# Will this change to a Trainium2 kernel pass its check?

The kernel runs 3 model parts in a row (vitl, musicgen, llama1b) on the 8 cores of one Trainium2 chip. It is written with Tile and Bass and kept as a source tree under src/, which a build step joins into one file. The check builds it, runs it in the instruction-level simulator with the race detector on, and compares the outputs with a reference. The source before the change passes.

## The change

~~~diff
--- a/src/common/consts.py
+++ b/src/common/consts.py
@@ -33,8 +33,10 @@
     for name in ("picks", "pick16", "odd", "own"):
         t = v.memset(c[name][:], 0.0)
     t.then_inc(s.dve, 1)
-    v.wait_ge(s.dve, n.dve + 2)
-    v.wait_ge(s.gp, n.gp + 2)
+    return n._replace(gp=n.gp + 3, dve=n.dve + 2)
+def build_picks(k, n):
+    nc, c, s = k.nc, k.sb, k.s
+    v = nc.vector
     with nc.allow_low_precision("sums of one 1 and zeros"):
         for i in range(NT):
             v.reduce_sum(c["picks"][:, i, J * i : J * i + J], c["ident"][:].rearrange("p (r j) -> p j r", j=J), axis=AX.X)
@@ -43,5 +45,5 @@
         src = c["ident"][:, 64 * h : 64 * h + 32].rearrange("p (i j o) -> p i j o", i=2, o=2)[:, :, :, 1]
         t = v.tensor_copy(c["odd"][:, h, :16].rearrange("p (i j) -> p i j", j=8), src)
     t.then_inc(s.dve, 1)
-    return n._replace(gp=n.gp + 3, dve=n.dve + 3)
+    return n._replace(dve=n.dve + 1)
 
--- a/src/common/mlp.py
+++ b/src/common/mlp.py
@@ -5,7 +5,7 @@
 DOWN = (7, 1, 2, 3, 4, 5)
 def up(k, n, w, first, parts, piece, leave):
     nc, sb, s = k.nc, k.sb, k.s
-    warm.idle(k, 14)
+    warm.idle(k, 8)
     nc.tensor.wait_ge(s.dve, n.dve)
     for a in range(2):
         slot = (piece + a) % AG_SLOTS
@@ -26,17 +26,24 @@
     nc, sb, s = k.nc, k.sb, k.s
     for load in range(first, first + parts):
         nc.tensor.wait_ge(s.load[load % RING], 16 * (load // RING + 1))
-    nc.tensor.wait_ge(*hidden)
     if tell:
         nc.gpsimd.wait_ge(s.pe, n.pe)
         exchange.tell(k, s.ag_free, release=[sb[f"ag{piece_in % AG_SLOTS}"][:], sb[f"ag{(piece_in + 1) % AG_SLOTS}"][:]])
         n = n._replace(tx=n.tx + 1)
+    def product(i, h, m):
+        return nc.tensor.matmul(k.ps[:, DOWN[2 * i + h], :], lhsT=sb["hid"][:, m, 128 * i : 128 * i + 128], rhs=sb[w][:, m, HALF * h : HALF * h + HALF], start=m == 0, stop=m == 3)
+    for h in range(2):
+        for m in range(3):
+            if h == 0:
+                nc.tensor.wait_ge(*hidden(m))
+            product(0, h, m)
+    nc.tensor.wait_ge(*hidden(3))
     for i in range(NT):
         for h in range(2):
+            for m in range(3 if i == 0 else 0, 4):
+                t = product(i, h, m)
+            t.then_inc(s.pe, 1)
             bank = k.ps[:, DOWN[2 * i + h], :]
-            for m in range(4):
-                t = nc.tensor.matmul(bank, lhsT=sb["hid"][:, m, 128 * i : 128 * i + 128], rhs=sb[w][:, m, HALF * h : HALF * h + HALF], start=m == 0, stop=m == 3)
-            t.then_inc(s.pe, 1)
             engine, copy, sem = (nc.vector, nc.vector.tensor_copy, s.dve) if h == 0 else (nc.scalar, nc.scalar.copy, s.act)
             engine.wait_ge(s.pe, n.pe + 2 * i + h + 1)
             copy(sb["part"][:, i, HALF * h : HALF * h + HALF], bank).then_inc(sem, 1)
@@ -47,7 +54,7 @@
             nc.gpsimd.wait_ge(s.rs_free, 16 * ((piece + i) // RS_SLOTS))
         exchange.scatter(k, sb[f"rs{slot}"][:], sb["part"][:, i, :], s.rs[slot], "R (S j) c -> S (R j) c")
     nc.tensor.wait_ge(s.dve, n.dve + 1)
-    warm.idle(k, 12)
+    warm.idle(k, 6)
     return n._replace(pe=n.pe + 6, act=n.act + 3, dve=n.dve + 3, tx=n.tx + 3)
 def collect(k, n, piece, tell):
     nc, sb, s = k.nc, k.sb, k.s
--- a/src/common/norm_rows.py
+++ b/src/common/norm_rows.py
@@ -29,7 +29,7 @@
     nc.gpsimd.tensor_tensor(mv[low, 3:4], mv[low, 2:3], sb["neghalf"][low, :], ALU.pow).then_inc(s.gp, 1)
     for a in range(2):
         nc.tensor.matmul(k.ps[:, 1 + a, 0:256], lhsT=shift, rhs=sb["sel8"][:, 2 * a : 2 * a + 2, :, :].rearrange("q k n l -> q (k n l)"), start=True, stop=False)
-    warm.idle(k, 9)
+    warm.idle(k, 6)
     nc.tensor.wait_ge(s.dve, n.dve + 7)
     for a in range(2):
         for b in range(2):
--- a/src/common/qkv.py
+++ b/src/common/qkv.py
@@ -1,6 +1,6 @@
 from src.common.sems import RING
 from src.common.shapes import ACT, ALU, KT, T, natural
-def run(k, n, w, first, rhs, order, when, bias=None):
+def run(k, n, w, first, rhs, order, when, banks, bias=None):
     nc, sb, s = k.nc, k.sb, k.s
     for j, name in enumerate(w):
         nc.tensor.wait_ge(s.load[(first + j) % RING], 16 * ((first + j) // RING + 1))
@@ -8,7 +8,7 @@
             if j == 0:
                 for sem, value in when.get(kk, ()):
                     nc.tensor.wait_ge(sem, value)
-            src, acc = rhs(kk), k.ps[:, 4 + j, :T]
+            src, acc = rhs(kk), k.ps[:, banks[j], :T]
             if len(src.shape) > 2:
                 acc = natural(acc)
             t = nc.tensor.matmul(acc, lhsT=sb[name][:, kk, :], rhs=src, start=a == 0, stop=a == KT - 1)
@@ -23,10 +23,10 @@
     nc.scalar.wait_ge(s.pe, n.pe + 1)
     for h in range(2):
         H = slice(64 * h, 64 * h + 64)
-        leave("act", sb["q2"][H, h, :], k.ps[H, 4, :T], 0, H).then_inc(s.act, 1)
+        leave("act", sb["q2"][H, h, :], k.ps[H, banks[0], :T], 0, H).then_inc(s.act, 1)
     nc.vector.wait_ge(s.pe, n.pe + 2)
-    leave("dve", sb["kT"][:], k.ps[:, 5, :T], 1, slice(0, 128)).then_inc(s.dve, 1)
+    leave("dve", sb["kT"][:], k.ps[:, banks[1], :T], 1, slice(0, 128)).then_inc(s.dve, 1)
     nc.scalar.wait_ge(s.pe, n.pe + 3)
-    leave("act", sb["vT"][:], k.ps[:, 6, :T], 2, slice(0, 128)).then_inc(s.act, 1)
+    leave("act", sb["vT"][:], k.ps[:, banks[2], :T], 2, slice(0, 128)).then_inc(s.act, 1)
     return n._replace(pe=n.pe + 3, act=n.act + 3, dve=n.dve + 1)
 
--- a/src/llama1b/config.py
+++ b/src/llama1b/config.py
@@ -1,5 +1,5 @@
 EPS = 1e-6
-GATE, UP, DOWN = 28, 32, 36
+GATE, UP, DOWN = 36, 44, 52
 VEC = 4
 SLOTS, OUT = 128, 96
 CHUNKS = 4
--- a/src/llama1b/down.py
+++ b/src/llama1b/down.py
@@ -9,7 +9,7 @@
     slot = lambda c: sb[f"rs{cfg.REDUCE + c // 2}"][:, HALF * (c % 2) : HALF * (c % 2) + HALF]
     for c in range(cfg.CHUNKS):
         nc.tensor.matmul(k.ps[32 * c : 32 * c + 32, 0, :], lhsT=sb["odd"][:, c % 2, :], rhs=sb["y1"][:], start=True, stop=False)
-    for load in range(cfg.DOWN, cfg.DOWN + 4):
+    for load in range(cfg.DOWN, cfg.DOWN + 8):
         nc.tensor.wait_ge(s.load[load % RING], 16 * (load // RING + 1))
     nc.tensor.wait_ge(s.dve, n.dve)
     for c in range(cfg.CHUNKS):
--- a/src/llama1b/gate_up.py
+++ b/src/llama1b/gate_up.py
@@ -9,27 +9,25 @@
         engine.wait_ge(s.dve, n.dve)
         engine.tensor_tensor(sb[f"lh{half}"][:], sb["lhall"][:], g, ALU.mult).then_inc(sem, 1)
     slots = lambda t: t.rearrange("p r (i j) -> p i r j", i=2)
-    for m in range(8):
-        for up in range(2):
-            acc = k.ps[:, 3 + 2 * (m % 2) + up, 0:128]
-            if m == 0:
-                for load in range(cfg.UP if up else cfg.GATE, (cfg.UP if up else cfg.GATE) + 4):
+    acc = lambda up, m: k.ps[:, 3 + 2 * up + m % 2, 128 * (m // 2) : 128 * (m // 2) + 128]
+    for up, (w, first) in enumerate((("l_wgate", cfg.GATE), ("l_wup", cfg.UP))):
+        for m in range(8):
+            if m >= 2:
+                nc.tensor.wait_ge(*((s.dve, n.dve + m) if up else (s.act, n.act + m - 1)))
+            for kk in range(16):
+                if m == 0 and kk % 2 == 0:
+                    load = first + kk // 2
                     nc.tensor.wait_ge(s.load[load % RING], 16 * (load // RING + 1))
-            if m >= 2 and not up:
-                nc.tensor.wait_ge(s.dve, n.dve + m)
-            for kk in range(16):
                 if m == 0 and not up and kk % 8 == 0:
                     nc.tensor.wait_ge(*((s.gp, n.gp + 1) if kk else (s.dve, n.dve + 1)))
-                t = nc.tensor.matmul(acc.rearrange("p (i r j) -> p i r j", i=2, r=8), lhsT=sb["l_wup" if up else "l_wgate"][:, kk, 128 * m : 128 * m + 128],
+                t = nc.tensor.matmul(acc(up, m).rearrange("p (i r j) -> p i r j", i=2, r=8), lhsT=sb[w][:, kk, 128 * m : 128 * m + 128],
                                      rhs=slots(sb[f"lh{kk // 8}"][:, :, kk % 8, :]), start=kk == 0, stop=kk == 15)
             t.then_inc(s.pe, 1)
-        gate, up_acc = (k.ps[:, 3 + 2 * (m % 2) + up, 0:128] for up in range(2))
-        nc.scalar.wait_ge(s.pe, n.pe + 2 * m + 1)
-        if m >= 2:
-            nc.scalar.wait_ge(s.dve, n.dve + m)
-        nc.scalar.activation(sb["sl"][:, m % 2, :], gate, ACT.Silu).then_inc(s.act, 1)
-        nc.vector.wait_ge(s.pe, n.pe + 2 * m + 2)
+    for m in range(8):
+        nc.scalar.wait_ge(s.pe, n.pe + m + 1)
+        nc.scalar.activation(sb["sl"][:, m, :], acc(0, m), ACT.Silu).then_inc(s.act, 1)
+        nc.vector.wait_ge(s.pe, n.pe + 8 + m + 1)
         nc.vector.wait_ge(s.act, n.act + m + 1)
-        nc.vector.tensor_tensor(sb["hidT"][:, m, :], up_acc, sb["sl"][:, m % 2, :], ALU.mult).then_inc(s.dve, 1)
+        nc.vector.tensor_tensor(sb["hidT"][:, m, :], acc(1, m), sb["sl"][:, m, :], ALU.mult).then_inc(s.dve, 1)
     return n._replace(pe=n.pe + 16, act=n.act + 8, dve=n.dve + 9, gp=n.gp + 1)
 
--- a/src/llama1b/norm.py
+++ b/src/llama1b/norm.py
@@ -30,7 +30,7 @@
     v.tensor_copy(mv[up, 3:4], mv[low, 3:4]).then_inc(s.dve, 1)
     v.wait_ge(s.dve, n.dve + 6)
     v.tensor_scalar(sb["scale"][:, 0:32].rearrange("p (h t) -> p h t", h=2), sb["odd"][:, :, :16], mv[:, 3:4], None, ALU.mult).then_inc(s.dve, 1)
-    warm.idle(k, 10)
+    warm.idle(k, 6)
     nc.tensor.wait_ge(s.dve, n.dve + 7)
     for q in range(4):
         t = nc.tensor.matmul(k.ps[:, 1, 32 * q : 32 * q + 32], lhsT=y1[:, 128 * q : 128 * q + 128], rhs=sb["scale"][:, 0:32], start=True, stop=True)
--- a/src/llama1b/plan.py
+++ b/src/llama1b/plan.py
@@ -7,14 +7,14 @@
     "l_wgate": ([128, 16, 1024], BF, 0), "l_wup": ([128, 16, 1024], BF, 32 * KB), "l_wdn": ([128, 8, 2048], BF, 64 * KB)}
 FRONT, FRONT_END = arena.stack(plan.LAYERS, [
     ("lh", [128, KT, 16], BF), ("lhall", [128, CORES, KT, 16], BF), ("lh0", [128, CORES, KT, 16], BF), ("lh1", [128, CORES, KT, 16], BF),
-    ("sl", [128, 2, 128], BF), ("hidT", [128, 8, 128], BF), ("fin", [128, HALF], BF)])
+    ("sl", [128, 8, 128], BF), ("hidT", [128, 8, 128], BF), ("fin", [128, HALF], BF)])
 BACK, BACK_END = arena.stack(plan.TABLE["q2"][2], [("lpart", [128, 2048], BF), *((f"y2_{c}", [128, HALF], BF) for c in range(cfg.CHUNKS))])
 assert BACK_END <= plan.TABLE["rec"][2]
 GAIN, END = arena.stack(plan.LAYERS + 21 * KB, [("gv", [16, 128], BF), ("gcol", [128, 16], FP)])
 TABLE = WEIGHTS | FRONT | BACK | GAIN
 def loads(k):
     rows = ((cfg.GATE, "l_wgate", "gate"), (cfg.UP, "l_wup", "up"), (cfg.DOWN, "l_wdn", "down"))
-    return [x for at, name, c in rows for x in parts(at, k.sb[name][:], tiles(k.io["llama1b_w_" + c]), 4)]
+    return [x for at, name, c in rows for x in parts(at, k.sb[name][:], tiles(k.io["llama1b_w_" + c]), 8)]
 def vectors(k):
     return [(k.sb["gv"][:], k.io["llama1b_g_m"].rearrange("(k p) -> k p", p=128))]
 
--- a/src/musicgen/attention.py
+++ b/src/musicgen/attention.py
@@ -4,8 +4,8 @@
 from src.musicgen import config as cfg
 def run(k, n):
     s, sb = k.s, k.sb
-    warm.idle(k, 14)
-    n = qkv.run(k, n, ("m_wq", "m_wk", "m_wv"), cfg.WQ, lambda kk: tile(k, cfg.GATHER_IN, kk), PIECE_TILES[0] + PIECE_TILES[1], arrivals(k, cfg.GATHER_IN))
+    warm.idle(k, 8)
+    n = qkv.run(k, n, ("m_wq", "m_wk", "m_wv"), cfg.WQ, lambda kk: tile(k, cfg.GATHER_IN, kk), PIECE_TILES[0] + PIECE_TILES[1], arrivals(k, cfg.GATHER_IN), (4, 5, 6))
     n = attend.run(k, n, causal=True)
     k.nc.gpsimd.wait_ge(s.dve, n.dve)
     exchange.scatter(k, sb["mixall1"][:, :384].rearrange("p (r l) -> p r l", r=8), sb["mixT"][:], s.mix[1], "R p S t -> S p R t")
--- a/src/musicgen/config.py
+++ b/src/musicgen/config.py
@@ -1,7 +1,7 @@
 EPS = 1e-5
 MK = 6
-MEM, WCK, WCV = 8, 9, 10
-WQ, WO, WCQ, WCO, WUP, WDN = 15, 18, 20, 22, 24, 26
+MEM, WCK, WCV = 10, 11, 12
+WQ, WO, WCQ, WCO, WUP, WDN = 17, 20, 24, 28, 32, 34
 VEC = 3
 GATHER_IN, GATHER_MLP, REDUCE = 2, 4, 3
 
--- a/src/musicgen/cross.py
+++ b/src/musicgen/cross.py
@@ -7,7 +7,7 @@
     nc, sb, s = k.nc, k.sb, k.s
     nc.tensor.wait_ge(s.act, n.act - 1)
     nc.tensor.wait_ge(s.dve, n.dve - 1)
-    for load in (cfg.WCQ, cfg.WCQ + 1):
+    for load in range(cfg.WCQ, cfg.WCQ + 4):
         nc.tensor.wait_ge(s.load[load % RING], 16 * (load // RING + 1))
     for r in range(CORES):
         for a, kk in enumerate(ORDER):
--- a/src/musicgen/mlp.py
+++ b/src/musicgen/mlp.py
@@ -8,7 +8,7 @@
         nc.scalar.wait_ge(s.pe, n.pe + m + 1)
         nc.scalar.activation(sb["hid"][:, m, :], k.ps[:, 3 + m, :T], ACT.Gelu_apprx_tanh).then_inc(s.act, 1)
     n = mlp.up(k, n, "m_wup", cfg.WUP, 2, cfg.GATHER_MLP, leave)._replace(act=n.act + 4)
-    n = mlp.down(k, n, "m_wdn", cfg.WDN, 2, cfg.REDUCE, (s.act, n.act), piece_in=cfg.GATHER_MLP, tell=False)
+    n = mlp.down(k, n, "m_wdn", cfg.WDN, 2, cfg.REDUCE, lambda m: (s.act, n.act - 3 + m), piece_in=cfg.GATHER_MLP, tell=False)
     nc.scalar.preload_act_table(ACT.Silu)
     return n
 
--- a/src/musicgen/plan.py
+++ b/src/musicgen/plan.py
@@ -22,9 +22,9 @@
             Load(cfg.WCK, sb["m_wck"][:], tiles(io["musicgen_w_ck"])), Load(cfg.WCV, sb["m_wcv"][:], tiles(io["musicgen_w_cv"]))]
 def loads(k):
     sb, io = k.sb, k.io
-    two = lambda at, c: parts(at, sb["m_w" + c][:], tiles(io["musicgen_w_" + {"up": "up", "dn": "down"}.get(c, c)]), 2)
+    some = lambda at, c, count: parts(at, sb["m_w" + c][:], tiles(io["musicgen_w_" + {"dn": "down"}.get(c, c)]), count)
     out = [Load(cfg.WQ + j, sb["m_w" + c][:], tiles(io["musicgen_w_" + c])) for j, c in enumerate("qkv")]
-    return out + two(cfg.WO, "o") + two(cfg.WCQ, "cq") + two(cfg.WCO, "co") + two(cfg.WUP, "up") + two(cfg.WDN, "dn")
+    return out + some(cfg.WO, "o", 4) + some(cfg.WCQ, "cq", 4) + some(cfg.WCO, "co", 4) + some(cfg.WUP, "up", 2) + some(cfg.WDN, "dn", 2)
 def vectors(k):
     io, sb, out = k.io, k.sb, []
     for i, c in enumerate("acm"):
--- a/src/musicgen/project.py
+++ b/src/musicgen/project.py
@@ -4,7 +4,7 @@
     nc, s, sb = k.nc, k.s, k.sb
     rows.residual(k, ["y0"])
     nc.tensor.wait_ge(s.mix[1], 16)
-    n = rows.project(k, n, "mixall1", "m_wo", cfg.WO, 2)
+    n = rows.project(k, n, "mixall1", "m_wo", cfg.WO, 4)
     src = k.ps[:, rows.BANK, :]
     n = norm_rows.run(k, n, src, (s.pe, n.pe), cfg.EPS, sb["gain2"][:], sb["shift2"][:], sb["mine0"])
     nc.scalar.wait_ge(s.dve, n.dve - 3)
--- a/src/musicgen/project_cross.py
+++ b/src/musicgen/project_cross.py
@@ -5,7 +5,7 @@
     nc, s, sb = k.nc, k.s, k.sb
     rows.residual(k, ["hi", "lo"])
     nc.tensor.wait_ge(s.dve, n.dve)
-    n = rows.project(k, n, "cmix", "m_wco", cfg.WCO, 2)
+    n = rows.project(k, n, "cmix", "m_wco", cfg.WCO, 4)
     src = k.ps[:, rows.BANK, :]
     n = norm_rows.run(k, n, src, (s.pe, n.pe), cfg.EPS, sb["gain3"][:], sb["shift3"][:], sb["mine1"])
     n = send(k, n, "mine1", cfg.GATHER_MLP)
--- a/src/schedule.py
+++ b/src/schedule.py
@@ -17,28 +17,28 @@
     nc, s = k.nc, k.s
     with section(k, "vitl", s.done[0]):
         nc.scalar.preload_act_table_set(EXP_LN)
-        stream.issue(k, w[0:8])
+        stream.issue(k, w[0:10])
         stream.vectors(k, nc.scalar, v_cfg.VEC_IN, v_plan.vectors_in(k))
         n = consts.build(k, n)
         nc.scalar.wait_ge(s.dve, 2)
         stream.vectors(k, nc.scalar, v_cfg.VEC_OWN, own_rows(k))
         stream.vectors(k, nc.scalar, v_cfg.VEC_MID, v_plan.vectors_mid(k))
         nc.tensor.wait_ge(s.dve, 1)
-        warm.idle(k, 24)
+        warm.idle(k, 16)
         n = v_norm.run(k, n)
         nc.gpsimd.wait_ge(s.pe, n.pe)
         exchange.tell(k, s.entered, release=[k.sb["x"][:], k.sb["xn"][:]])
         n = n._replace(tx=1)
-        stream.issue(k, w[8:15], after=[(s.pe, n.pe)])
+        stream.issue(k, w[10:20], after=[(s.pe, n.pe)])
         n = v_attention.run(k, n)
         n = m_source.run(k, n)
-        warm.idle(k, 8)
-        stream.issue(k, w[15:19], after=[(s.mix[0], 16)])
+        warm.idle(k, 4)
+        stream.issue(k, w[20:22], after=[(s.mix[0], 16)])
         stream.vectors(k, nc.sync, m_cfg.VEC, m_plan.vectors(k))
         n = v_project.run(k, n)
-        stream.issue(k, w[19:21], after=[(s.ag[1], 16)])
+        stream.issue(k, w[22:25], after=[(s.ag[1], 16)])
         n = v_mlp.run(k, n)
-        stream.issue(k, w[21:22], after=[(s.rs[2], 16)])
+        stream.issue(k, w[25:26], after=[(s.rs[2], 16)])
         n = v_out.run(k, n)
         close(k, n)
     return n
@@ -46,20 +46,21 @@
     nc, s = k.nc, k.s
     with section(k, "musicgen", s.done[1], [(s.stored[0], "y0all")]):
         n = m_norm.run(k, n)
+        nc.gpsimd.wait_ge(s.ag[3], 16)
         n = outputs.send(k, n, "y0", "y0all", s.rows[0])
-        stream.issue(k, w[22:28], after=[(s.ag[3], 16)])
+        stream.issue(k, w[26:32], after=[(s.ag[3], 16)])
         n = m_attention.run(k, n)
-        warm.idle(k, 10)
+        warm.idle(k, 5)
         nc.gpsimd.wait_ge(s.rows[0], 96)
         nc.gpsimd.nop().then_inc(s.stored[0], 1)
-        stream.issue(k, w[28:33], after=[(s.mix[1], 16)])
+        stream.issue(k, w[32:44], after=[(s.mix[1], 16)])
         n = m_project.run(k, n)
         n = m_cross.queries(k, n)
         n = m_cross.run(k, n)
         n = m_project_cross.run(k, n)
-        stream.issue(k, w[33:35], after=[(s.ag[1], 32)])
+        stream.issue(k, w[44:48], after=[(s.ag[1], 32)])
         n = m_mlp.run(k, n)
-        stream.issue(k, w[35:36], after=[(s.rs[1], 32)])
+        stream.issue(k, w[48:49], after=[(s.rs[1], 32)])
         stream.vectors(k, nc.sync, l_cfg.VEC, l_plan.vectors(k))
         n = m_out.run(k, n)
         close(k, n)
@@ -70,9 +71,10 @@
     with section(k, "llama1b", s.done[2], [(s.stored[1], "y1all")] + [(s.stored[2 + c], f"y2_{c}") for c in chunks]):
         n = l_norm.run(k, n)
         n = l_norm.gain(k, n)
+        nc.gpsimd.wait_ge(s.lh, 16)
         n = outputs.send(k, n, "y1", "y1all", s.rows[1])
-        stream.issue(k, w[36:40], after=[(s.lh, 16)])
-        warm.idle(k, 12)
+        stream.issue(k, w[49:60], after=[(s.lh, 16)])
+        warm.idle(k, 6)
         n = l_gate_up.run(k, n)
         nc.gpsimd.wait_ge(s.rows[1], 96)
         nc.gpsimd.nop().then_inc(s.stored[1], 1)
--- a/src/vitl/attention.py
+++ b/src/vitl/attention.py
@@ -1,10 +1,12 @@
-from src.common import attend, exchange, qkv
+from src.common import attend, consts, exchange, qkv
 from src.common.shapes import ALU, KT
 from src.vitl import config as cfg
+from src.vitl.norm_in import LEAVE, count
 def run(k, n):
     s, sb = k.s, k.sb
-    when = {kk: [(s.act, n.act - 3 + kk // 2)] if kk % 2 == 0 else [(s.dve, n.dve - 3 + kk // 2)] for kk in range(KT)}
-    n = qkv.run(k, n, ("v_wq", "v_wk", "v_wv"), cfg.WQ, lambda kk: sb["hT"][:, kk, :], range(KT), when, bias=sb["vcol"][:, 16:19])
+    when = {kk: [(s.act, n.act - 3 + count(kk, 0)) if e == 0 else (s.dve, n.dve - 5 + count(kk, 1))] for kk, e in enumerate(LEAVE)}
+    n = qkv.run(k, n, ("v_wq", "v_wk", "v_wv"), cfg.WQ, lambda kk: sb["hT"][:, kk, :], range(KT), when, (4, 5, 6), bias=sb["vcol"][:, 16:19])
+    n = consts.build_picks(k, n)
     n = attend.run(k, n, causal=False)
     k.nc.gpsimd.wait_ge(s.dve, n.dve)
     k.nc.gpsimd.wait_ge(s.entered, 16)
--- a/src/vitl/config.py
+++ b/src/vitl/config.py
@@ -1,5 +1,5 @@
 EPS = 1e-5
-X, WQ, WO, WUP, WDN = 0, 3, 6, 11, 13
+X, WQ, WO, WUP, WDN = 0, 3, 6, 13, 15
 VEC_IN, VEC_OWN, VEC_MID = 0, 1, 2
 SIGMOID = 1.702
 
--- a/src/vitl/mlp.py
+++ b/src/vitl/mlp.py
@@ -14,7 +14,7 @@
         nc.vector.wait_ge(s.act, n.act + m + 1)
         nc.vector.scalar_tensor_tensor(hid[:, m, :], bank, vcol[:, 19 + m : 20 + m], sig[:, m % 2, :], ALU.add, ALU.mult).then_inc(s.dve, 1)
     n = mlp.up(k, n, "v_wup", cfg.WUP, 2, 0, leave)._replace(act=n.act + 4, dve=n.dve + 4)
-    n = mlp.down(k, n, "v_wdn", cfg.WDN, 2, 0, (s.dve, n.dve), piece_in=0, tell=True)
+    n = mlp.down(k, n, "v_wdn", cfg.WDN, 2, 0, lambda m: (s.dve, n.dve - 3 + m), piece_in=0, tell=True)
     nc.scalar.preload_act_table_set("natural_log_exp_and_others")
     return n
 
--- a/src/vitl/norm_in.py
+++ b/src/vitl/norm_in.py
@@ -1,44 +1,52 @@
-from src.common.shapes import ACT, ALU, KT, NT, narrow
+from src.common.shapes import ACT, ALU, D, KT, NT
 from src.vitl import config as cfg
-NORMED = (8, 12, 13)
-def turned(k, kk):
-    bank, at = kk % 2 + 2 * (kk // 4), 384 * (kk // 2 % 2)
-    return narrow(k, bank)[:, at : at + 384]
+LEAVE = (0, 1, 1, 0, 1, 1, 0, 1)
+BANKS = (4, 5, 6, 0, 1, 2, 3, 7)
+def count(k, engine):
+    return sum(e == engine for e in LEAVE[: k + 1])
 def run(k, n):
     nc, sb, s = k.nc, k.sb, k.s
     x, xn, st, mv, vcol = (sb[c] for c in ("x", "xn", "st_in", "mv_in", "vcol"))
     ident = sb["ident"]
-    def norm(i):
-        nc.vector.wait_ge(s.gp, n.gp + i + 1)
-        nc.vector.tensor_scalar(xn[:, i, :], x[:, i, :], mv[:, i, 0:1], mv[:, i, 3:4], ALU.subtract, ALU.mult).then_inc(s.dve, 1)
-    for i in range(NT):
-        nc.vector.wait_ge(s.load[cfg.X + i], 16)
-        nc.vector.bn_stats(st[:, i, 0:6], x[:, i, 0:512])
-        nc.vector.bn_stats(st[:, i, 6:12], x[:, i, 512:1024]).then_inc(s.dve, 1)
-        nc.vector.wait_ge(s.dve, n.dve + 4 * i + 1)
-        nc.vector.bn_aggr(mv[:, i, 0:2], st[:, i, :]).then_inc(s.dve, 1)
-        nc.vector.wait_ge(s.dve, n.dve + 4 * i + 2)
-        nc.vector.tensor_scalar(mv[:, i, 2:3], mv[:, i, 1:2], cfg.EPS, None, ALU.add).then_inc(s.dve, 1)
-        nc.gpsimd.wait_ge(s.dve, n.dve + 4 * i + 3)
-        nc.gpsimd.tensor_tensor(mv[:, i, 3:4], mv[:, i, 2:3], sb["neghalf"][:], ALU.pow).then_inc(s.gp, 1)
-        if i == 0:
-            nc.vector.wait_ge(s.pe, n.pe + 1)
-            nc.vector.tensor_copy(vcol[:, 0:23], narrow(k, 4)[:, 0:23]).then_inc(s.dve, 1)
-        else:
-            norm(i - 1)
-    norm(NT - 1)
+    v, a, g = nc.vector, nc.scalar, nc.gpsimd
+    a.wait_ge(s.load[cfg.X + 2], 16)
+    a.activation(xn[:, 2, :], x[:, 2, :], ACT.Identity, scale=-1.0 / D, accum_out=mv[:, 2, 0:1]).then_inc(s.act, 1)
+    a.wait_ge(s.act, n.act + 1)
+    a.activation(xn[:, 2, :], x[:, 2, :], ACT.Square, bias=mv[:, 2, 0:1], accum_out=mv[:, 2, 1:2]).then_inc(s.act, 1)
+    g.wait_ge(s.act, n.act + 2)
+    g.tensor_scalar(mv[:, 2, 2:3], mv[:, 2, 1:2], 1.0 / D, cfg.EPS, ALU.mult, ALU.add).then_inc(s.gp, 1)
+    g.wait_ge(s.gp, n.gp + 1)
+    g.tensor_tensor(mv[:, 2, 3:4], mv[:, 2, 2:3], sb["neghalf"][:], ALU.pow).then_inc(s.gp, 1)
+    for i in range(2):
+        v.wait_ge(s.load[cfg.X + i], 16)
+        v.bn_stats(st[:, i, 0:6], x[:, i, 0:512])
+        v.bn_stats(st[:, i, 6:12], x[:, i, 512:1024]).then_inc(s.dve, 1)
+        v.wait_ge(s.dve, n.dve + 2 * i + 1)
+        v.bn_aggr(mv[:, i, 0:2], st[:, i, :]).then_inc(s.dve, 1)
+        g.wait_ge(s.dve, n.dve + 2 * i + 2)
+        g.tensor_scalar(mv[:, i, 2:3], mv[:, i, 1:2], cfg.EPS, None, ALU.add).then_inc(s.gp, 1)
+        g.wait_ge(s.gp, n.gp + 2 * i + 3)
+        g.tensor_tensor(mv[:, i, 3:4], mv[:, i, 2:3], sb["neghalf"][:], ALU.pow).then_inc(s.gp, 1)
+    v.wait_ge(s.pe, n.pe + 1)
+    v.tensor_copy(vcol[:, 0:23], k.ps[:, 7, 384:407]).then_inc(s.dve, 1)
+    for at, i, op in ((2, 2, ALU.add), (4, 0, ALU.subtract), (6, 1, ALU.subtract)):
+        v.wait_ge(s.gp, n.gp + at)
+        v.tensor_scalar(xn[:, i, :], x[:, i, :], mv[:, i, 0:1], mv[:, i, 3:4], op, ALU.mult).then_inc(s.dve, 1)
     nc.tensor.wait_ge(s.gp, n.gp - 1)
     nc.tensor.wait_ge(s.vec[cfg.VEC_IN], 16 * 6)
-    nc.tensor.transpose(narrow(k, 4)[:, 0:23], sb["vp"][:], ident[:23, :23]).then_inc(s.pe, 1)
-    for i in range(NT):
-        nc.tensor.wait_ge(s.dve, n.dve + NORMED[i])
+    nc.tensor.matmul(k.ps[:, 7, 384:407], lhsT=sb["vp"][:], rhs=ident[:23, :23], start=True, stop=True).then_inc(s.pe, 1)
+    for a_, i in enumerate((2, 0, 1)):
+        nc.tensor.wait_ge(s.dve, n.dve + 6 + a_)
         for kk in range(KT):
-            t = nc.tensor.transpose(turned(k, kk)[:, 128 * i : 128 * i + 128], xn[:, i, 128 * kk : 128 * kk + 128], ident[:])
+            t = nc.tensor.matmul(k.ps[:, BANKS[kk], 128 * i : 128 * i + 128], lhsT=xn[:, i, 128 * kk : 128 * kk + 128], rhs=ident[:], start=True, stop=True)
         t.then_inc(s.pe, 1)
-    nc.scalar.wait_ge(s.pe, n.pe + 4)
-    nc.vector.wait_ge(s.pe, n.pe + 4)
-    for kk in range(0, KT, 2):
-        nc.scalar.activation(sb["hT"][:, kk, :], turned(k, kk), ACT.Identity, bias=vcol[:, 8 + kk : 9 + kk], scale=vcol[:, kk : kk + 1]).then_inc(s.act, 1)
-        nc.vector.tensor_scalar(sb["hT"][:, kk + 1, :], turned(k, kk + 1), vcol[:, kk + 1 : kk + 2], vcol[:, 9 + kk : 10 + kk], ALU.mult, ALU.add).then_inc(s.dve, 1)
-    return n._replace(pe=n.pe + 4, act=n.act + 4, dve=n.dve + 17, gp=n.gp + 3)
+    a.wait_ge(s.pe, n.pe + 4)
+    v.wait_ge(s.pe, n.pe + 4)
+    for kk, engine in enumerate(LEAVE):
+        gain, bias, src = vcol[:, kk : kk + 1], vcol[:, 8 + kk : 9 + kk], k.ps[:, BANKS[kk], 0:384]
+        if engine == 0:
+            a.activation(sb["hT"][:, kk, :], src, ACT.Identity, bias=bias, scale=gain).then_inc(s.act, 1)
+        else:
+            v.tensor_scalar(sb["hT"][:, kk, :], src, gain, bias, ALU.mult, ALU.add).then_inc(s.dve, 1)
+    return n._replace(pe=n.pe + 4, act=n.act + 5, dve=n.dve + 13, gp=n.gp + 6)
 
--- a/src/vitl/plan.py
+++ b/src/vitl/plan.py
@@ -19,7 +19,7 @@
     sb, io = k.sb, k.io
     out = [Load(cfg.X + i, sb["x"][:, i, :], io["vitl_x"][128 * i : 128 * i + 128, :]) for i in range(NT)]
     out += [Load(cfg.WQ + j, sb["v_w" + c][:], tiles(io["vitl_w_" + c])) for j, c in enumerate("qkv")]
-    return out + parts(cfg.WO, sb["v_wo"][:], tiles(io["vitl_w_o"]), 2)
+    return out + parts(cfg.WO, sb["v_wo"][:], tiles(io["vitl_w_o"]), 4)
 def loads_mlp(k):
     sb, io = k.sb, k.io
     return parts(cfg.WUP, sb["v_wup"][:], tiles(io["vitl_w_up"]), 2) + parts(cfg.WDN, sb["v_wdn"][:], tiles(io["vitl_w_down"]), 2)
--- a/src/vitl/project.py
+++ b/src/vitl/project.py
@@ -7,7 +7,7 @@
     nc.tensor.wait_ge(s.vec[cfg.VEC_MID], 16 * 5)
     rows.residual(k, ["own"], "v_bo")
     nc.tensor.wait_ge(s.mix[0], 16)
-    n = rows.project(k, n, "mixall0", "v_wo", cfg.WO, 2)
+    n = rows.project(k, n, "mixall0", "v_wo", cfg.WO, 4)
     src = k.ps[:, rows.BANK, :]
     n = norm_rows.run(k, n, src, (s.pe, n.pe), cfg.EPS, sb["gain0"][:], sb["shift0"][:], sb["mine0"])
     n = send(k, n, "mine0", 0)
~~~

## Review

The change renumbers loads, moves waits and reassigns PSUM banks. The new slices run to w[49:60]. How does src/common/stream.py map a load number to a semaphore and check that a ring slot is not reused early?

~~~text
$ cat -n src/common/stream.py | sed -n '1,24p'
1	from typing import Any, NamedTuple
2	from src.common.sems import RING
3	class Load(NamedTuple):
4	    n: int
5	    dst: Any
6	    src: Any
7	def check(loads):
8	    assert [x.n for x in loads] == list(range(len(loads)))
9	    return loads
10	def issue(k, loads, after=()):
11	    for sem, value in after:
12	        k.nc.sync.wait_ge(sem, value)
13	    for n, dst, src in loads:
14	        if n >= RING:
15	            k.nc.sync.wait_ge(k.s.load[n % RING], 16 * (n // RING))
16	        k.nc.sync.dma_start(out=dst, in_=src).then_inc(k.s.load[n % RING], 16)
17	def vectors(k, engine, batch, pairs):
18	    for dst, src in pairs:
19	        engine.dma_start(out=dst, in_=src).then_inc(k.s.vec[batch], 16)
20	def tiles(w):
21	    return w.rearrange("(k p) m -> p k m", p=128)
22	def parts(first, dst, src, count):
23	    step = dst.shape[1] // count
24	    return [Load(first + a, dst[:, step * a : step * a + step, :], src[:, step * a : step * a + step, :]) for a in range(count)]
~~~

Lines 14 to 16 of src/common/stream.py make load n wait for load n-RING before it is issued. Which semaphores does src/common/sems.py declare, and how large is RING?

~~~text
$ cat -n src/common/sems.py | sed -n '1,39p'
1	from typing import Any, NamedTuple
2	RING = 8
3	AG_SLOTS = 4
4	RS_SLOTS = 4
5	class Sems(NamedTuple):
6	    pe: Any
7	    act: Any
8	    dve: Any
9	    gp: Any
10	    load: list
11	    vec: list
12	    entered: Any
13	    mix: list
14	    ag: list
15	    ag_free: Any
16	    rs: list
17	    rs_free: Any
18	    kv: Any
19	    rows: list
20	    lh: Any
21	    lrs: list
22	    fin: list
23	    sent: Any
24	    done: list
25	    stored: list
26	def allocate(tc):
27	    own = lambda name: tc.alloc_semaphore(name)
28	    far = lambda name: tc.alloc_semaphore(name, fresh=True)
29	    return Sems(
30	        pe=own("pe"), act=own("act"), dve=own("dve"), gp=own("gp"),
31	        load=[own(f"load{i}") for i in range(RING)],
32	        vec=[own(f"vec{i}") for i in range(6)],
33	        entered=far("entered"),
34	        mix=[far(f"mix{i}") for i in range(2)],
35	        ag=[far(f"ag{i}") for i in range(AG_SLOTS)], ag_free=far("ag_free"),
36	        rs=[far(f"rs{i}") for i in range(RS_SLOTS)], rs_free=far("rs_free"),
37	        kv=far("kv"), rows=[far(f"rows{i}") for i in range(2)], lh=far("lh"), lrs=[far(f"lrs{i}") for i in range(4)], fin=[far(f"fin{i}") for i in range(4)],
38	        sent=own("sent"), done=[own(f"done{i}") for i in range(3)], stored=[own(f"stored{i}") for i in range(6)],
39	    )
~~~

src/common/sems.py line 2 sets RING to 8, so load n waits for load n-8. The new slices let m_wq, m_wk and m_wv (loads 17 to 19) start before s.mix[0]. Where does src/vitl/plan.py place its tensors?

~~~text
$ cat -n src/vitl/plan.py | sed -n '1,36p'
1	from src.common import arena
2	from src.common.arena import BF, FP, KB
3	from src.common.plan import LAYERS
4	from src.common.shapes import D, HALF, KT, NT, T
5	from src.common.stream import Load, parts, tiles
6	from src.vitl import config as cfg
7	WEIGHTS = {
8	    "v_wq": ([128, KT, 128], BF, 0), "v_wk": ([128, KT, 128], BF, 2 * KB), "v_wv": ([128, KT, 128], BF, 4 * KB),
9	    "v_wo": ([128, KT, D], BF, 6 * KB), "v_wup": ([128, KT, 512], BF, 22 * KB), "v_wdn": ([128, 4, D], BF, 30 * KB),
10	}
11	X_AT, XN_AT, HT_AT = LAYERS, LAYERS + 6 * KB, LAYERS + 12 * KB
12	OTHERS, END = arena.stack(LAYERS + 18 * KB, [
13	    ("own", [128, HALF], BF), ("vp", [23, 128], BF), ("vcol", [128, 24], FP), ("bup_s", [128, 4], FP),
14	    ("st_in", [128, NT, 12], FP), ("mv_in", [128, NT, 4], FP),
15	    ("v_bo", [2, HALF], BF), ("v_bdn", [2, HALF], BF)])
16	TABLE = WEIGHTS | OTHERS | {
17	    "x": ([128, NT, D], BF, X_AT), "xn": ([128, NT, D], BF, XN_AT), "hT": ([128, KT, T], BF, HT_AT)}
18	def loads_front(k):
19	    sb, io = k.sb, k.io
20	    out = [Load(cfg.X + i, sb["x"][:, i, :], io["vitl_x"][128 * i : 128 * i + 128, :]) for i in range(NT)]
21	    out += [Load(cfg.WQ + j, sb["v_w" + c][:], tiles(io["vitl_w_" + c])) for j, c in enumerate("qkv")]
22	    return out + parts(cfg.WO, sb["v_wo"][:], tiles(io["vitl_w_o"]), 2)
23	def loads_mlp(k):
24	    sb, io = k.sb, k.io
25	    return parts(cfg.WUP, sb["v_wup"][:], tiles(io["vitl_w_up"]), 2) + parts(cfg.WDN, sb["v_wdn"][:], tiles(io["vitl_w_down"]), 2)
26	def vectors_in(k):
27	    vp, io = k.sb["vp"], k.io
28	    row = lambda v: v.rearrange("(k p) -> k p", p=128)
29	    at = {"g_a": 0, "b_a": 8, "b_q": 16, "b_k": 17, "b_v": 18, "b_up": 19}
30	    return [(vp[r : r + io["vitl_" + c].shape[0] // 128, :], row(io["vitl_" + c])) for c, r in at.items()]
31	def vectors_mid(k):
32	    io, sb = k.io, k.sb
33	    gain = io["vitl_g_m"].rearrange("(n f) -> n f", n=2)
34	    out = [(sb["gain0"][64 * n : 64 * n + 64, :], gain[n : n + 1, :].broadcast_to([64, HALF])) for n in range(2)]
35	    out.append((sb["shift0"][:], io["vitl_b_m"].rearrange("(k p) -> k p", p=128)))
36	    return out + [(sb["v_" + c][:], io["vitl_b_" + d].rearrange("(n f) -> n f", n=2)) for c, d in (("bo", "o"), ("bdn", "down"))]
~~~

Loads 17 to 35 belong to musicgen. At which offsets does src/musicgen/plan.py place the musicgen weights and the other musicgen tensors?

~~~text
$ cat -n src/musicgen/plan.py | sed -n '1,34p'
1	from src.common import arena
2	from src.common.arena import BF, KB
3	from src.common.plan import LAYERS
4	from src.common.shapes import CORES, D, HALF, KT, NT, OWN
5	from src.common.stream import Load, parts, tiles
6	from src.musicgen import config as cfg
7	WEIGHTS = {
8	    "m_wck": ([128, cfg.MK, 128], BF, 38 * KB), "m_wcv": ([128, cfg.MK, 128], BF, 38 * KB + 1536),
9	    "m_wq": ([128, KT, 128], BF, 41 * KB), "m_wk": ([128, KT, 128], BF, 43 * KB), "m_wv": ([128, KT, 128], BF, 45 * KB),
10	    "m_wo": ([128, KT, D], BF, 47 * KB), "m_wcq": ([128, KT, D], BF, 63 * KB), "m_wco": ([128, KT, D], BF, 79 * KB),
11	    "m_wup": ([128, KT, 512], BF, 96 * KB), "m_wdn": ([128, 4, D], BF, 104 * KB),
12	}
13	OTHERS, END = arena.stack(LAYERS, [
14	    ("mem", [128, 128 * cfg.MK], BF), ("memT", [128, cfg.MK, 128], BF), ("kvmine", [128, 2, 128], BF),
15	    ("kv", [128, CORES, 2, 128], BF), ("cq", [128, CORES, 2, 64], BF), ("cp", [128, CORES, 2, OWN], BF),
16	    ("ctop", [128, CORES], BF), ("ctopT", [CORES, 2, 64], BF), ("crec", [128, CORES, OWN], arena.FP),
17	    ("cmix", [128, CORES * OWN + 16], BF), ("y1all", [128, NT, D], BF)])
18	TABLE = WEIGHTS | OTHERS
19	def loads_source(k):
20	    sb, io = k.sb, k.io
21	    return [Load(cfg.MEM, sb["mem"][:], io["musicgen_mem"]),
22	            Load(cfg.WCK, sb["m_wck"][:], tiles(io["musicgen_w_ck"])), Load(cfg.WCV, sb["m_wcv"][:], tiles(io["musicgen_w_cv"]))]
23	def loads(k):
24	    sb, io = k.sb, k.io
25	    two = lambda at, c: parts(at, sb["m_w" + c][:], tiles(io["musicgen_w_" + {"up": "up", "dn": "down"}.get(c, c)]), 2)
26	    out = [Load(cfg.WQ + j, sb["m_w" + c][:], tiles(io["musicgen_w_" + c])) for j, c in enumerate("qkv")]
27	    return out + two(cfg.WO, "o") + two(cfg.WCQ, "cq") + two(cfg.WCO, "co") + two(cfg.WUP, "up") + two(cfg.WDN, "dn")
28	def vectors(k):
29	    io, sb, out = k.io, k.sb, []
30	    for i, c in enumerate("acm"):
31	        gain = io["musicgen_g_" + c].rearrange("(n f) -> n f", n=2)
32	        out += [(sb[f"gain{i + 1}"][64 * h : 64 * h + 64, :], gain[h : h + 1, :].broadcast_to([64, HALF])) for h in range(2)]
33	        out.append((sb[f"shift{i + 1}"][:], io["musicgen_b_" + c].rearrange("(k p) -> k p", p=128)))
34	    return out
~~~

The change widens the llama1b tile sl from 2 to 8 slots. What do lines 1 to 19 of src/llama1b/plan.py place in front of and behind sl?

~~~text
$ cat -n src/llama1b/plan.py | sed -n '1,19p'
1	from src.common import arena, plan
2	from src.common.arena import BF, FP, KB
3	from src.common.shapes import CORES, HALF, KT
4	from src.common.stream import parts, tiles
5	from src.llama1b import config as cfg
6	WEIGHTS = {
7	    "l_wgate": ([128, 16, 1024], BF, 0), "l_wup": ([128, 16, 1024], BF, 32 * KB), "l_wdn": ([128, 8, 2048], BF, 64 * KB)}
8	FRONT, FRONT_END = arena.stack(plan.LAYERS, [
9	    ("lh", [128, KT, 16], BF), ("lhall", [128, CORES, KT, 16], BF), ("lh0", [128, CORES, KT, 16], BF), ("lh1", [128, CORES, KT, 16], BF),
10	    ("sl", [128, 2, 128], BF), ("hidT", [128, 8, 128], BF), ("fin", [128, HALF], BF)])
11	BACK, BACK_END = arena.stack(plan.TABLE["q2"][2], [("lpart", [128, 2048], BF), *((f"y2_{c}", [128, HALF], BF) for c in range(cfg.CHUNKS))])
12	assert BACK_END <= plan.TABLE["rec"][2]
13	GAIN, END = arena.stack(plan.LAYERS + 21 * KB, [("gv", [16, 128], BF), ("gcol", [128, 16], FP)])
14	TABLE = WEIGHTS | FRONT | BACK | GAIN
15	def loads(k):
16	    rows = ((cfg.GATE, "l_wgate", "gate"), (cfg.UP, "l_wup", "up"), (cfg.DOWN, "l_wdn", "down"))
17	    return [x for at, name, c in rows for x in parts(at, k.sb[name][:], tiles(k.io["llama1b_w_" + c]), 4)]
18	def vectors(k):
19	    return [(k.sb["gv"][:], k.io["llama1b_g_m"].rearrange("(k p) -> k p", p=128))]
~~~

The tables show sl growing to 2048 bytes, so FRONT ends at 256+3*2048+2048+2048+1024=11520 bytes, below y1all at 13888. Open hazards: constants moved late, PSUM banks, llama1b acc regions, early m_wq loads, gpsimd ordering. What does src/common/consts.py build, in which order and with which increments?

~~~text
$ cat -n src/common/consts.py | sed -n '1,46p'
1	from src.common import arena
2	from src.common.arena import BF, FP
3	from src.common.shapes import ALU, AX, J, NT
4	NEG = -(2.0 ** 100)
5	TABLE, _END = arena.stack(arena.CONSTS, [
6	    ("ident", [128, 128], BF), ("mask_qk", [128, 128], BF), ("mask_kq", [128, 128], BF), ("ones", [128, 64], BF),
7	    ("picks", [128, NT, 64], BF), ("half2", [2, 2, 64], BF), ("sel8", [8, 4, 2, 64], BF), ("minus3", [3, 3, 128], BF),
8	    ("minus8", [8, 8, 128], BF), ("pick16", [128, 32], BF), ("odd", [128, 2, 32], BF), ("neghalf", [128, 1], FP), ("zeros", [128, 512], BF)])
9	assert _END <= arena.STATE
10	def diagonal(nc, t, pattern, value):
11	    nc.gpsimd.affine_select(t, t, pattern, ALU.not_equal, value, base=0, channel_multiplier=1)
12	def build(k, n):
13	    nc, c, s = k.nc, k.sb, k.s
14	    g = nc.gpsimd
15	    g.memset(c["ident"][:], 0.0)
16	    for name in ("half2", "minus3", "mask_qk", "mask_kq", "sel8", "minus8", "q2"):
17	        g.memset(c[name][:], 0.0)
18	    g.memset(c["neghalf"][:], -0.5).then_inc(s.gp, 1)
19	    g.wait_ge(s.gp, n.gp + 1)
20	    g.affine_select(c["ident"][:], c["ident"][:], [[-1, 128]], ALU.not_equal, 1.0, base=0, channel_multiplier=1).then_inc(s.gp, 1)
21	    diagonal(nc, c["minus3"][:], [[-1, 3], [0, 128]], -1.0)
22	    diagonal(nc, c["half2"][:], [[-1, 2], [0, 64]], 1.0)
23	    diagonal(nc, c["minus8"][:], [[-1, 8], [0, 128]], -1.0)
24	    diagonal(nc, c["sel8"][:], [[-1, 4], [-4, 2], [0, 64]], 1.0)
25	    for q, name in ((1, "mask_qk"), (-1, "mask_kq")):
26	        t = g.affine_select(c[name][:], c[name][:], [[-q, 128]], ALU.is_ge, NEG, base=0, channel_multiplier=q)
27	    t.then_inc(s.gp, 1)
28	    v = nc.vector
29	    v.memset(c["zeros"][:], 0.0).then_inc(s.dve, 1)
30	    v.memset(c["ones"][:], 1.0)
31	    for name in ("mixall0", "mixall1"):
32	        v.memset(c[name][:, 384:], 0.0)
33	    for name in ("picks", "pick16", "odd", "own"):
34	        t = v.memset(c[name][:], 0.0)
35	    t.then_inc(s.dve, 1)
36	    v.wait_ge(s.dve, n.dve + 2)
37	    v.wait_ge(s.gp, n.gp + 2)
38	    with nc.allow_low_precision("sums of one 1 and zeros"):
39	        for i in range(NT):
40	            v.reduce_sum(c["picks"][:, i, J * i : J * i + J], c["ident"][:].rearrange("p (r j) -> p j r", j=J), axis=AX.X)
41	        v.reduce_sum(c["pick16"][:, :16].rearrange("p (i j) -> p i j", j=8), c["ident"][:].rearrange("p (i r j) -> p i j r", i=2, j=8), axis=AX.X)
42	    for h in range(2):
43	        src = c["ident"][:, 64 * h : 64 * h + 32].rearrange("p (i j o) -> p i j o", i=2, o=2)[:, :, :, 1]
44	        t = v.tensor_copy(c["odd"][:, h, :16].rearrange("p (i j) -> p i j", j=8), src)
45	    t.then_inc(s.dve, 1)
46	    return n._replace(gp=n.gp + 3, dve=n.dve + 3)
~~~

Which PSUM banks does src/common/attend.py write, and which counts relative to n.dve and n.act does each engine wait for once one DVE increment is added before it?

~~~text
$ cat -n src/common/attend.py | sed -n '1,80p'
1	from src.common.shapes import ACT, ALU, AX, NT, T, by_token, narrow, natural
2	KEYED = ((6, 0, 1), (2, 3, 4))
3	SCALE = 0.125
4	def run(k, n, causal):
5	    nc, sb, s = k.nc, k.sb, k.s
6	    q2, kT, p, v, top, topT = (sb[c] for c in ("q2", "kT", "p", "v", "top", "topT"))
7	    lo = lambda b: 128 * b if causal else 0
8	    def scores(h, i):
9	        w = 128 * (i + 1) if causal else T
10	        bank = k.ps[:, 3 * h + i, :]
11	        t = nc.tensor.matmul(bank[:, :w], lhsT=q2[:, h, 128 * i : 128 * i + 128], rhs=kT[:, :w], start=True, stop=not causal)
12	        if causal:
13	            t = nc.tensor.matmul(bank[:, 128 * i : w], lhsT=sb["ident"][:], rhs=sb["mask_qk"][:], start=False, stop=True)
14	        t.then_inc(s.pe, 1)
15	    def keyed(h, b):
16	        bank = k.ps[:, KEYED[h][b], :]
17	        nc.tensor.matmul(bank[:, lo(b) : T], lhsT=kT[:, 128 * b : 128 * b + 128], rhs=q2[:, h, lo(b) :], start=True, stop=False)
18	        if causal:
19	            nc.tensor.matmul(bank[:, lo(b) : lo(b) + 128], lhsT=sb["ident"][:], rhs=sb["mask_kq"][:], start=False, stop=False)
20	    def fold(h, b):
21	        bank = k.ps[:, KEYED[h][b], :]
22	        for i in range(lo(b) // 128, NT):
23	            t = nc.tensor.matmul(bank[:, 128 * i : 128 * i + 128], lhsT=sb["minus3"][:, i, :], rhs=topT[:, h, :], start=False, stop=i == NT - 1)
24	        t.then_inc(s.pe, 1)
25	    def turn_top(h):
26	        nc.tensor.transpose(narrow(k, 7)[0:3, 512 + 128 * h : 640 + 128 * h], top[:, h, 0:3], sb["ident"][:]).then_inc(s.pe, 1)
27	    def weigh(h):
28	        H = slice(64 * h, 64 * h + 64)
29	        for b in range(NT):
30	            nc.tensor.wait_ge(s.act, n.act + 2 + 3 * h + b)
31	            nc.tensor.matmul(k.ps[H, 5, lo(b) : T], lhsT=v[:, b, H], rhs=p[:, h, b, lo(b) :], start=b == 0, stop=b == NT - 1)
32	            t = nc.tensor.matmul(k.ps[H, 6, lo(b) : T], lhsT=sb["ones"][:], rhs=p[:, h, b, lo(b) :], start=b == 0, stop=b == NT - 1)
33	        return t
34	    nc.tensor.wait_ge(s.act, n.act - 1)
35	    nc.tensor.wait_ge(s.dve, n.dve)
36	    for h in range(2):
37	        for i in range(NT):
38	            scores(h, i)
39	    nc.tensor.wait_ge(s.act, n.act)
40	    for i in range(NT):
41	        t = nc.tensor.transpose(narrow(k, 7)[:, 128 * i : 128 * i + 128], sb["vT"][:, 128 * i : 128 * i + 128], sb["ident"][:])
42	    t.then_inc(s.pe, 1)
43	    for b in range(NT):
44	        if b:
45	            nc.tensor.wait_ge(s.dve, n.dve + b)
46	        keyed(0, b)
47	    nc.tensor.wait_ge(s.dve, n.dve + 3)
48	    nc.tensor.wait_ge(s.act, n.act + 1)
49	    turn_top(0)
50	    keyed(1, 0)
51	    nc.tensor.wait_ge(s.dve, n.dve + 5)
52	    for b in range(NT):
53	        fold(0, b)
54	    keyed(1, 1)
55	    nc.tensor.wait_ge(s.dve, n.dve + 6)
56	    keyed(1, 2)
57	    nc.tensor.wait_ge(s.dve, n.dve + 7)
58	    turn_top(1)
59	    nc.tensor.wait_ge(s.dve, n.dve + 8)
60	    for b in range(NT):
61	        fold(1, b)
62	    weigh(0)
63	    weigh(1).then_inc(s.pe, 1)
64	    def maxima(h, i):
65	        w = 128 * (i + 1) if causal else T
66	        nc.vector.wait_ge(s.pe, n.pe + 3 * h + i + 1)
67	        nc.vector.reduce_max(top[:, h, i : i + 1], k.ps[:, 3 * h + i, :w], axis=AX.X).then_inc(s.dve, 1)
68	    def topT_out(h):
69	        nc.vector.wait_ge(s.pe, n.pe + 8 + 4 * h)
70	        nc.vector.tensor_copy(topT[:, h, :], narrow(k, 7)[0:3, 512 + 128 * h : 640 + 128 * h]).then_inc(s.dve, 1)
71	    for i in range(NT):
72	        maxima(0, i)
73	    maxima(1, 0)
74	    topT_out(0)
75	    maxima(1, 1)
76	    maxima(1, 2)
77	    topT_out(1)
78	    nc.vector.wait_ge(s.act, n.act + 9)
79	    nc.vector.tensor_tensor(by_token(sb["mixT"][:]), natural(k.ps[:, 5, :T]), natural(sb["rec"][:]), ALU.mult).then_inc(s.dve, 1)
80	    nc.scalar.wait_ge(s.pe, n.pe + 7)
~~~

How do the two projections before the change order their hidden wait, their banks and their sends in src/common/mlp.py, and which banks do up and down share?

~~~text
$ cat -n src/common/mlp.py | sed -n '1,63p'
1	from src.common import exchange, warm
2	from src.common.norm_rows import PIECE_TILES
3	from src.common.sems import AG_SLOTS, RING, RS_SLOTS
4	from src.common.shapes import D, HALF, NT, T, by_token, natural
5	DOWN = (7, 1, 2, 3, 4, 5)
6	def up(k, n, w, first, parts, piece, leave):
7	    nc, sb, s = k.nc, k.sb, k.s
8	    warm.idle(k, 14)
9	    nc.tensor.wait_ge(s.dve, n.dve)
10	    for a in range(2):
11	        slot = (piece + a) % AG_SLOTS
12	        nc.tensor.wait_ge(s.ag[slot], 16 * ((piece + a) // AG_SLOTS + 1))
13	        if a == 0:
14	            for load in range(first, first + parts):
15	                nc.tensor.wait_ge(s.load[load % RING], 16 * (load // RING + 1))
16	        for m in range(4):
17	            for q, kk in enumerate(PIECE_TILES[a]):
18	                t = nc.tensor.matmul(natural(k.ps[:, 3 + m, :T]), lhsT=sb[w][:, kk, 128 * m : 128 * m + 128],
19	                                     rhs=by_token(sb[f"ag{slot}"][:, :, q, :]), start=a + q == 0, stop=a * q == 3)
20	            if a:
21	                t.then_inc(s.pe, 1)
22	    for m in range(4):
23	        leave(m)
24	    return n._replace(pe=n.pe + 4)
25	def down(k, n, w, first, parts, piece, hidden, piece_in, tell):
26	    nc, sb, s = k.nc, k.sb, k.s
27	    for load in range(first, first + parts):
28	        nc.tensor.wait_ge(s.load[load % RING], 16 * (load // RING + 1))
29	    nc.tensor.wait_ge(*hidden)
30	    if tell:
31	        nc.gpsimd.wait_ge(s.pe, n.pe)
32	        exchange.tell(k, s.ag_free, release=[sb[f"ag{piece_in % AG_SLOTS}"][:], sb[f"ag{(piece_in + 1) % AG_SLOTS}"][:]])
33	        n = n._replace(tx=n.tx + 1)
34	    for i in range(NT):
35	        for h in range(2):
36	            bank = k.ps[:, DOWN[2 * i + h], :]
37	            for m in range(4):
38	                t = nc.tensor.matmul(bank, lhsT=sb["hid"][:, m, 128 * i : 128 * i + 128], rhs=sb[w][:, m, HALF * h : HALF * h + HALF], start=m == 0, stop=m == 3)
39	            t.then_inc(s.pe, 1)
40	            engine, copy, sem = (nc.vector, nc.vector.tensor_copy, s.dve) if h == 0 else (nc.scalar, nc.scalar.copy, s.act)
41	            engine.wait_ge(s.pe, n.pe + 2 * i + h + 1)
42	            copy(sb["part"][:, i, HALF * h : HALF * h + HALF], bank).then_inc(sem, 1)
43	        nc.gpsimd.wait_ge(s.dve, n.dve + i + 1)
44	        nc.gpsimd.wait_ge(s.act, n.act + i + 1)
45	        slot = (piece + i) % RS_SLOTS
46	        if piece + i >= RS_SLOTS:
47	            nc.gpsimd.wait_ge(s.rs_free, 16 * ((piece + i) // RS_SLOTS))
48	        exchange.scatter(k, sb[f"rs{slot}"][:], sb["part"][:, i, :], s.rs[slot], "R (S j) c -> S (R j) c")
49	    nc.tensor.wait_ge(s.dve, n.dve + 1)
50	    warm.idle(k, 12)
51	    return n._replace(pe=n.pe + 6, act=n.act + 3, dve=n.dve + 3, tx=n.tx + 3)
52	def collect(k, n, piece, tell):
53	    nc, sb, s = k.nc, k.sb, k.s
54	    slots = [(piece + i) % RS_SLOTS for i in range(NT)]
55	    for i, slot in enumerate(slots):
56	        nc.tensor.wait_ge(s.rs[slot], 16 * ((piece + i) // RS_SLOTS + 1))
57	        for h in range(2):
58	            t = nc.tensor.matmul(k.ps[64 * h : 64 * h + 64, 0, :], lhsT=sb["picks"][:, i, :], rhs=sb[f"rs{slot}"][:, HALF * h : HALF * h + HALF], start=False, stop=i == NT - 1)
59	    t.then_inc(s.pe, 1)
60	    if tell:
61	        nc.gpsimd.wait_ge(s.pe, n.pe + 1)
62	        exchange.tell(k, s.rs_free, release=[sb[f"rs{slot}"][:] for slot in slots])
63	    return n._replace(pe=n.pe + 1, tx=n.tx + tell)
~~~

In the changed gate_up each bank waits for the leave of m-2, and hidden(m) is n.dve-3+m or n.act-3+m. Which banks and counts did src/common/qkv.py use, and does its first loop wait for all hT tiles?

~~~text
$ cat -n src/common/qkv.py | sed -n '1,31p'
1	from src.common.sems import RING
2	from src.common.shapes import ACT, ALU, KT, T, natural
3	def run(k, n, w, first, rhs, order, when, bias=None):
4	    nc, sb, s = k.nc, k.sb, k.s
5	    for j, name in enumerate(w):
6	        nc.tensor.wait_ge(s.load[(first + j) % RING], 16 * ((first + j) // RING + 1))
7	        for a, kk in enumerate(order):
8	            if j == 0:
9	                for sem, value in when.get(kk, ()):
10	                    nc.tensor.wait_ge(sem, value)
11	            src, acc = rhs(kk), k.ps[:, 4 + j, :T]
12	            if len(src.shape) > 2:
13	                acc = natural(acc)
14	            t = nc.tensor.matmul(acc, lhsT=sb[name][:, kk, :], rhs=src, start=a == 0, stop=a == KT - 1)
15	        t.then_inc(s.pe, 1)
16	    def leave(engine, dst, src, j, rows):
17	        if bias is None:
18	            return nc.scalar.copy(dst, src) if engine == "act" else nc.vector.tensor_copy(dst, src)
19	        b = bias[rows, j : j + 1]
20	        if engine == "act":
21	            return nc.scalar.activation(dst, src, ACT.Identity, bias=b)
22	        return nc.vector.tensor_scalar(dst, src, b, None, ALU.add)
23	    nc.scalar.wait_ge(s.pe, n.pe + 1)
24	    for h in range(2):
25	        H = slice(64 * h, 64 * h + 64)
26	        leave("act", sb["q2"][H, h, :], k.ps[H, 4, :T], 0, H).then_inc(s.act, 1)
27	    nc.vector.wait_ge(s.pe, n.pe + 2)
28	    leave("dve", sb["kT"][:], k.ps[:, 5, :T], 1, slice(0, 128)).then_inc(s.dve, 1)
29	    nc.scalar.wait_ge(s.pe, n.pe + 3)
30	    leave("act", sb["vT"][:], k.ps[:, 6, :T], 2, slice(0, 128)).then_inc(s.act, 1)
31	    return n._replace(pe=n.pe + 3, act=n.act + 3, dve=n.dve + 1)
~~~

In src/llama1b/norm.py, on which engine and at which line is s.lh sent, since the change makes gpsimd wait for s.lh before the y1 send?

~~~text
$ cat -n src/llama1b/norm.py | sed -n '1,42p'
1	from src.common import exchange, warm
2	from src.common.shapes import ALU
3	from src.llama1b import config as cfg
4	def gain(k, n):
5	    nc, sb, s = k.nc, k.sb, k.s
6	    nc.tensor.wait_ge(s.vec[cfg.VEC], 16)
7	    turned = k.ps[:, 2, :].bitcast(sb["gv"][:].dtype)[:, 0:16]
8	    nc.tensor.transpose(turned, sb["gv"][:], sb["ident"][:16, :16]).then_inc(s.pe, 1)
9	    nc.vector.wait_ge(s.pe, n.pe + 1)
10	    nc.vector.tensor_copy(sb["gcol"][:], turned).then_inc(s.dve, 1)
11	    return n._replace(pe=n.pe + 1, dve=n.dve + 1)
12	def run(k, n):
13	    nc, sb, s = k.nc, k.sb, k.s
14	    st, mv, y1 = sb["stats"], sb["mv"], sb["y1"]
15	    up, low = slice(64, 128), slice(0, 64)
16	    v = nc.vector
17	    v.wait_ge(s.act, n.act)
18	    v.bn_stats(st[:, 0:6], y1[:]).then_inc(s.dve, 1)
19	    v.wait_ge(s.dve, n.dve + 1)
20	    v.tensor_copy(st[low, 6:12], st[up, 0:6]).then_inc(s.dve, 1)
21	    v.wait_ge(s.dve, n.dve + 2)
22	    v.bn_aggr(mv[low, 0:2], st[low, :]).then_inc(s.dve, 1)
23	    v.wait_ge(s.dve, n.dve + 3)
24	    v.scalar_tensor_tensor(mv[low, 2:3], mv[low, 0:1], mv[low, 0:1], mv[low, 1:2], ALU.mult, ALU.add).then_inc(s.dve, 1)
25	    v.wait_ge(s.dve, n.dve + 4)
26	    v.tensor_scalar(mv[low, 4:5], mv[low, 2:3], cfg.EPS, None, ALU.add).then_inc(s.dve, 1)
27	    nc.gpsimd.wait_ge(s.dve, n.dve + 5)
28	    nc.gpsimd.tensor_tensor(mv[low, 3:4], mv[low, 4:5], sb["neghalf"][low, :], ALU.pow).then_inc(s.gp, 1)
29	    v.wait_ge(s.gp, n.gp + 1)
30	    v.tensor_copy(mv[up, 3:4], mv[low, 3:4]).then_inc(s.dve, 1)
31	    v.wait_ge(s.dve, n.dve + 6)
32	    v.tensor_scalar(sb["scale"][:, 0:32].rearrange("p (h t) -> p h t", h=2), sb["odd"][:, :, :16], mv[:, 3:4], None, ALU.mult).then_inc(s.dve, 1)
33	    warm.idle(k, 10)
34	    nc.tensor.wait_ge(s.dve, n.dve + 7)
35	    for q in range(4):
36	        t = nc.tensor.matmul(k.ps[:, 1, 32 * q : 32 * q + 32], lhsT=y1[:, 128 * q : 128 * q + 128], rhs=sb["scale"][:, 0:32], start=True, stop=True)
37	    t.then_inc(s.pe, 1)
38	    nc.scalar.wait_ge(s.pe, n.pe + 1)
39	    nc.scalar.copy(sb["lh"][:].rearrange("p (h q) t -> p q h t", h=2), k.ps[:, 1, 0:128].rearrange("p (q h t) -> p q h t", q=4, h=2)).then_inc(s.act, 1)
40	    nc.gpsimd.wait_ge(s.act, n.act + 1)
41	    exchange.gather(k, sb["lhall"][:].rearrange("p r k t -> p r (k t)"), sb["lh"][:].rearrange("p k t -> p (k t)"), s.lh, "R p f -> S p R f")
42	    return n._replace(pe=n.pe + 1, act=n.act + 1, dve=n.dve + 7, gp=n.gp + 1, tx=n.tx + 1)
~~~

src/llama1b/norm.py line 41 queues the lh gather on gpsimd before the new s.lh wait. In src/common/norm_rows.py, which banks and counts are used around the shortened idle loop, and which engine reads banks 1 and 2 before the projections write them again?

~~~text
$ cat -n src/common/norm_rows.py | sed -n '1,52p'
1	from src.common import warm
2	from src.common.shapes import ALU, HALF, OWN
3	PIECE_TILES = ((0, 1, 4, 5), (2, 3, 6, 7))
4	def run(k, n, src, ready, eps, gain, shift, mine, vectors=()):
5	    nc, sb, s = k.nc, k.sb, k.s
6	    st, mv, hg, scale = (sb[c] for c in ("stats", "mv", "hg", "scale"))
7	    up, low = slice(64, 128), slice(0, 64)
8	    v = nc.vector
9	    v.wait_ge(*ready)
10	    if vectors:
11	        v.wait_ge(*vectors)
12	        nc.tensor.wait_ge(*vectors)
13	    v.bn_stats(st[:, 0:6], src).then_inc(s.dve, 1)
14	    v.wait_ge(s.dve, n.dve + 1)
15	    v.tensor_copy(st[low, 6:12], st[up, 0:6]).then_inc(s.dve, 1)
16	    v.wait_ge(s.dve, n.dve + 2)
17	    v.bn_aggr(mv[low, 0:2], st[low, :]).then_inc(s.dve, 1)
18	    v.wait_ge(s.dve, n.dve + 3)
19	    v.tensor_copy(mv[up, 0:1], mv[low, 0:1]).then_inc(s.dve, 1)
20	    v.wait_ge(s.dve, n.dve + 4)
21	    v.scalar_tensor_tensor(hg[:], src, mv[:, 0:1], gain, ALU.subtract, ALU.mult).then_inc(s.dve, 1)
22	    v.wait_ge(s.gp, n.gp + 2)
23	    v.tensor_copy(mv[up, 3:4], mv[low, 3:4]).then_inc(s.dve, 1)
24	    v.wait_ge(s.dve, n.dve + 6)
25	    v.tensor_scalar(scale[:], sb["ident"][:], mv[:, 3:4], None, ALU.mult).then_inc(s.dve, 1)
26	    nc.gpsimd.wait_ge(s.dve, n.dve + 3)
27	    nc.gpsimd.tensor_scalar(mv[low, 2:3], mv[low, 1:2], eps, None, ALU.add).then_inc(s.gp, 1)
28	    nc.gpsimd.wait_ge(s.gp, n.gp + 1)
29	    nc.gpsimd.tensor_tensor(mv[low, 3:4], mv[low, 2:3], sb["neghalf"][low, :], ALU.pow).then_inc(s.gp, 1)
30	    for a in range(2):
31	        nc.tensor.matmul(k.ps[:, 1 + a, 0:256], lhsT=shift, rhs=sb["sel8"][:, 2 * a : 2 * a + 2, :, :].rearrange("q k n l -> q (k n l)"), start=True, stop=False)
32	    warm.idle(k, 9)
33	    nc.tensor.wait_ge(s.dve, n.dve + 7)
34	    for a in range(2):
35	        for b in range(2):
36	            at = 128 * (2 * a + b)
37	            t = nc.tensor.matmul(k.ps[:, 1 + a, 128 * b : 128 * b + 128], lhsT=hg[:, at : at + 128], rhs=scale[:], start=False, stop=b == 1)
38	        t.then_inc(s.pe, 1)
39	    def out(a):
40	        return (mine[:, 4 * a : 4 * a + 4, :].rearrange("p (n b) l -> p b n l", n=2),
41	                k.ps[:, 1 + a, 0:256].rearrange("p (b n l) -> p b n l", b=2, n=2)[:, :, :, :OWN])
42	    nc.scalar.wait_ge(s.pe, n.pe + 1)
43	    nc.scalar.copy(*out(0)).then_inc(s.act, 1)
44	    v.wait_ge(s.pe, n.pe + 2)
45	    v.tensor_copy(*out(1)).then_inc(s.dve, 1)
46	    return n._replace(pe=n.pe + 2, act=n.act + 1, dve=n.dve + 8, gp=n.gp + 2)
47	def keep(k, n, src):
48	    nc, sb, s = k.nc, k.sb, k.s
49	    nc.scalar.copy(sb["hi"][:], src).then_inc(s.act, 1)
50	    nc.vector.wait_ge(s.act, n.act + 1)
51	    nc.vector.tensor_tensor(sb["lo"][:], src, sb["hi"][:], ALU.subtract).then_inc(s.dve, 1)
52	    return n._replace(act=n.act + 1, dve=n.dve + 1)
~~~

Open: accum_out semantics in the library, and outputs.py and exchange.py, which were not read. Does the changed kernel pass the check?

## Verdict

1. Loads become 60; m_wq to m_wv start earlier, m_wup and m_wdn later (s.mix[1] in place of s.ag[3]). stream.py lines 14-16 still chain load n to n-8. m_wq to m_wv lie at 41-47 KB, past v_wdn's end at 38 KB. l_wup parts 0-3 (32-48 KB) now wait for s.ag[1] at 32, sent after m_wo is used.
2. build_picks moves behind qkv. norm_in's DVE waits cover gp and dve; attend.py line 35 waits n.dve, now including its increment.
3. norm_in uses all eight banks. Its counts are 13 dve, 6 gp, 5 act; `when` matches. qkv.py's first pass waits for every hT tile before bank 5 or 6 is written; bank 7 is rewritten only after those waits.
4. mlp.down opens banks 7 and 1 after hidden(0). Bank 1's ACT reader (norm_rows.py line 43) precedes it: ACT order in musicgen, s.act wait in vitl. Banks 3-5 follow hidden(3).
5. gate_up: s.act n.act+m-1 and s.dve n.dve+m protect each bank from its leave at m-2; sl has eight slots, so ACT needs no DVE wait. FRONT ends at 11520, below y1all at 13888.
6. The gpsimd wait on s.lh follows its own send (norm.py line 41): no cycle.
7. The heaviest risk, open: accum_out must overwrite unwritten mv and its increment must follow the accumulator read. Likely so.

Forecast: passes.

## The check

~~~text
tile_stack_vitl_musicgen_llama1b.py: 40 modules, 1169 lines
Relative error of output 0 in the simulator: 3.888e-03
Relative error of output 1 in the simulator: 6.328e-03
Relative error of output 2 in the simulator: 7.626e-03
1 passed
~~~

## What the pass rests on

The check passed, so accum_out and the unread files did not make it fail. The change cuts m_wcq into quarters, loads 24 to 27, and cross.py waits for four. With the old count of two, does the check report that the reads of the last two quarters are unordered with their transfers?

The range of four in queries of src/musicgen/cross.py orders the products that read m_wcq tiles 4 to 7 after loads 26 and 27. Before that point the lines read show the tensor engine waiting for loads 17 to 19, and project.py handing the four m_wo loads, 20 to 23, to rows.project, which was not read; they show the tensor engine waiting for no later load. With a range of two, nothing in those lines orders the two transfers with the reads. Both are issued after s.ag[3], so the bytes have likely arrived, and a data race on m_wcq should be reported.

~~~diff
--- a/src/musicgen/cross.py
+++ b/src/musicgen/cross.py
@@ -7,7 +7,7 @@
     nc, sb, s = k.nc, k.sb, k.s
     nc.tensor.wait_ge(s.act, n.act - 1)
     nc.tensor.wait_ge(s.dve, n.dve - 1)
-    for load in range(cfg.WCQ, cfg.WCQ + 4):
+    for load in range(cfg.WCQ, cfg.WCQ + 2):
         nc.tensor.wait_ge(s.load[load % RING], 16 * (load // RING + 1))
     for r in range(CORES):
         for a, kk in enumerate(ORDER):
~~~

The build should succeed and the run should stop with a RaceCondition between a matmul that reads m_wcq in the cross queries and the transfer of load 26 or 27, likely with no deadlock and no wrong values reported first.

~~~text
tile_stack_vitl_musicgen_llama1b.py: 40 modules, 1169 lines
E   concourse.bass_interp.WorkerRaceCondition: Worker process crashed during simulation: 1 (exit code 1), 2 (exit code 1), 3 (exit code 1), 4 (exit code 1), 5 (exit code 1), 6 (exit code 1), 7 (exit code 1), 8 (exit code 1)
E   Worker 1 raised bass_rust.RaceCondition: Single-core race (core 0)
E   READ(timed_kernel/m_wcq_171) without proper synchronization with prior op WRITE(timed_kernel/m_wcq_171) that updates load2 to 64, but this READ only waited on load2 >= 48. The prior op is SDMA packets on HWDGE queue of SP (qSPDynamicHW) engines 0,1,2,3,4,5,6,7,8,9,10,11,12,13,14,15 (#35 on engine 0).
E   Prior Instruction I-878 :  SP DMACopy wait:S[load2]>=48 out=[dt.bfloat16@timed_kernel/m_wcq_171_set+4096:[[8192, 128], [1024, 2], [1, 1024]]] in=[dt.bfloat16@musicgen_w_cq_set+524288:[[1024, 128], [131072, 2], [1, 1024]]] queue=qSPDynamicHW mode=Copy oob_is_err=True cce_op=AluOpType.bypass single_packet=False ant_dge_precooked=True  update:S[load2]+=16 layer=timed_kernel
E   Current Instruction I-1140 :  PE Matmult out=[dt.float32@banks_set+1536:[[4096, 128], [1, 48]]] in=[dt.bfloat16@timed_kernel/mine0_111_set+96:[[384, 128], [1, 48]], dt.bfloat16@timed_kernel/m_wcq_171_set+4096:[[8192, 128], [1, 128]]] start_tensor_calc=False stop_tensor_calc=False tile_size=(128, 128) tile_position=(0, 0)  layer=timed_kernel
E   Prior WRITE AP: PhysicalAccessPattern(ap=[[8192, 128], [1024, 2], [1, 1024]], offset=4096, dtype=dt.bfloat16, dynamic_ap_info=None, memref='timed_kernel/m_wcq_171', memsetref='timed_kernel/m_wcq_171_set', shape_register=None, bass_ap=None)
E   Current READ AP: PhysicalAccessPattern(ap=[[8192, 128], [1, 128]], offset=4096, dtype=dt.bfloat16, dynamic_ap_info=None, memref='timed_kernel/m_wcq_171', memsetref='timed_kernel/m_wcq_171_set', shape_register=None, bass_ap=None)
E   Shadow view of prior WRITE:616
E   Shadow view of current READ:739
E   Prior Instruction Traceback:
E     File "test_sim_stack_vitl_musicgen_llama1b.py", line 1161, in test_tile_stack_vitl_musicgen_llama1b
E       _rtest()
E     File "test_sim_stack_vitl_musicgen_llama1b.py", line 867, in test_tile_stack_vitl_musicgen_llama1b
E       _ret = tile_stack_vitl_musicgen_llama1b_kernel(tc, ins, outs)
E     File "src/main.py:20, in tile_stack_vitl_musicgen_llama1b_kernel
E       schedule__run(common_shapes__Kit(tc, nc, common_sems__allocate(tc), sb, arena.psum, io), common_shapes__Counts(), outs)
E     File "src/schedule.py:91, in schedule__run
E       n = schedule__musicgen(k, n, w)
E     File "src/schedule.py:51, in schedule__musicgen
E       common_stream__issue(k, w[26:32], after=[(s.ag[3], 16)])
E     File "src/common/stream.py:16, in common_stream__issue
E       k.nc.sync.dma_start(out=dst, in_=src).then_inc(k.s.load[n % common_sems__RING], 16)
E   Current Instruction Traceback:
E     File "test_sim_stack_vitl_musicgen_llama1b.py", line 1161, in test_tile_stack_vitl_musicgen_llama1b
E       _rtest()
E     File "test_sim_stack_vitl_musicgen_llama1b.py", line 867, in test_tile_stack_vitl_musicgen_llama1b
E       _ret = tile_stack_vitl_musicgen_llama1b_kernel(tc, ins, outs)
E     File "src/main.py:20, in tile_stack_vitl_musicgen_llama1b_kernel
E       schedule__run(common_shapes__Kit(tc, nc, common_sems__allocate(tc), sb, arena.psum, io), common_shapes__Counts(), outs)
E     File "src/schedule.py:91, in schedule__run
E       n = schedule__musicgen(k, n, w)
E     File "src/schedule.py:58, in schedule__musicgen
E       n = musicgen_cross__queries(k, n)
E     File "src/musicgen/cross.py:14, in musicgen_cross__queries
E       t = nc.tensor.matmul(k.ps[:, 3 + r // 4, 48 * (r % 4) : 48 * (r % 4) + 48], lhsT=sb["m_wcq"][:, kk, 128 * r : 128 * r + 128],
E   caused by RuntimeError: in instruction I-1140: OpDebugInfo(OpDebugInfoData { op_name: None, tensorizer_id: None, filename: Some("tile_stack_vitl_musicgen_llama1b.py"), lineno: Some(628), bass_funcname: Some("musicgen_cross__queries"), kernel_name: Some("test_tile_stack_vitl_musicgen_llama1b:timed_kernel"), 
E   (The other workers' errors are in this exception's `raised`, and on stderr.)
1 failed
~~~

## Why

src/musicgen/plan.py now cuts m_wcq into four loads, 24 to 27, and queries in src/musicgen/cross.py waits for all four before its products; the changed kernel passed. With the range cut back to two and nothing else changed, worker 1 raised RaceCondition: the PE matmul at cross.py line 14 read m_wcq bytes that load 26 writes, taking load2 to 64, while it had waited only for load2 >= 48. The message names load2 alone, so load 27 is not isolated. Nor do the runs isolate build_picks, the banks in norm_in.py, hidden(m) in mlp.py or the waits in gate_up.py. In these runs the kernel held where queries waited for as many loads as plan.py cuts m_wcq into, and failed where it waited for two of four.

Read before the verdict: src/common/stream.py:1-24, src/common/sems.py:1-39, src/vitl/plan.py:1-36, src/musicgen/plan.py:1-34, src/llama1b/plan.py:1-19, src/common/consts.py:1-46, src/common/attend.py:1-80, src/common/mlp.py:1-63, src/common/qkv.py:1-31, src/llama1b/norm.py:1-42, src/common/norm_rows.py:1-52.
